# Will this change to a Trainium2 kernel pass its check?

The kernel runs 3 model parts in a row (gte, moonl, ernie) on the 8 cores of one Trainium2 chip. It is written with Tile and Bass and kept as a source tree under src/, which a build step joins into one file. The check builds it, runs it in the instruction-level simulator with the race detector on, and compares the outputs with a reference. The source before the change passes.

## The change

~~~diff
--- a/src/common/attention.py
+++ b/src/common/attention.py
@@ -27,6 +27,7 @@
             mix(n - 2)
         if i < len(ahead):
             score(ahead[i])
+        a.beside_pe(n)
     for n in (last - 1, last):
         pe.wait_ge(s.p, a.t0 + n + 1)
         mix(n)
@@ -48,6 +49,7 @@
             for out, cols in a.weights(h, i):
                 last = act.activation(out, a.bank_t(h, i)[:, cols], ACT.Exp, scale=a.scale)
             last.then_inc(s.p, 1)
+            a.beside_act(a.t * h + i)
 def dve(k, a):
     dve, s = k.nc.vector, k.s
     def maxima(n):
--- a/src/common/norms.py
+++ b/src/common/norms.py
@@ -1,7 +1,7 @@
 from src.common import warm
 from src.common.isa import ACT, ALU, cast, spread
 TABLES = "natural_log_exp_and_others"
-X1M, X1S, X1, X1F, Y0, H, Y0S, H2, EH6, EH2 = range(1, 11)
+X1M, X1S, X1, X1F, Y0, H, H2, Y0S, EH6, EH2 = range(1, 11)
 def colsum(nc, out, ones, src, tiles, start=True, stop=True):
     for j, t in enumerate(tiles):
         last = nc.tensor.matmul(out, ones, src[:, t, :], start=start and j == 0, stop=stop and j == len(tiles) - 1)
--- a/src/common/sems.py
+++ b/src/common/sems.py
@@ -7,7 +7,7 @@
     "zb", "nz", "ns", "nc", "nq", "ng", "nl", "nr", "nt", "no",
     "mtd", "op", "gt", "up", "ga", "hd", "dn", "pt", "su",
     "ro", "mt8", "mtp", "mtc", "lt", "la", "lx", "lz", "ltt", "rk", "rq", "qx", "lp", "kn", "ke", "qo_d", "qo_a", "ko", "rx", "y1", "y3",
-    "fh", "fg", "fa", "fd", "fp", "fs", "mz",
+    "fx", "fh", "fg", "fa", "fd", "fp", "fs", "mz",
     "kp", "kev_a", "kev_d", "ep", "er", "em", "ew", "en", "er3", "ex", "eh", "ed", "ef", "ey",
     "rwp", "rw", "rwa",
     "hi", "xa", "xx1", "xs1", "xps", "xp1_1", "xp1_2", "xp1_3", "l0", "xk", "xl", "xn", "xr", "xm", "xx2", "xp2_1", "xp2_2", "xp2_3", "l1", "l1b", "xf1", "xp3_1", "xp3_2", "xp3_3", "xo", "xh", "x2A", "xf", "sent",
--- a/src/ernie/attn.py
+++ b/src/ernie/attn.py
@@ -7,7 +7,6 @@
     return k.bank.f32(b, COLS * n).rearrange("p (t c) -> p t c", c=COLS)
 def pe(k):
     pe, e, s = k.nc.tensor, k.e, k.s
-    landed(k, pe, "vc")
     pe.wait_ge(s.er, 3)
     new = k.bank.f32(5, COLS)
     for j in range(SEQ):
@@ -32,6 +31,7 @@
     for t in range(NK):
         last = pe.matmul(k.bank.f32(4, COLS), k.c.ones[:], e.pT[:, t, :], start=t == 0, stop=t == NK - 1)
     last.then_inc(s.ep, 1)
+    landed(k, pe, "vc")
     for j in range(SEQ):
         k.fill(1)
         for t in range(NK):
--- a/src/ernie/keys.py
+++ b/src/ernie/keys.py
@@ -1,28 +1,29 @@
 from src.common.stream import landed
 GROUPS = [list(range(g, min(g + 4, 66))) for g in range(0, 66, 4)]
-EARLY, LATE = range(8), range(8, len(GROUPS))
-ON_DVE = (0, 2, 4, 6, 9, 12, 15)
+EARLY, BESIDE, LATE = range(5), range(5, 13), range(13, len(GROUPS))
+ON_DVE = (0, 2, 4, 13, 15)
 ON_ACT = tuple(g for g in range(len(GROUPS)) if g not in ON_DVE)
+HALF = 8
 def bank(k, g):
-    return k.bank.f32(((4, 5, 6, 7) if g in EARLY else (2, 3, 4, 7))[g % 4], 128 * len(GROUPS[g]))
-def copied(k, engine, g):
-    for sem, groups in ((k.s.kev_d, ON_DVE), (k.s.kev_a, ON_ACT)):
-        if g in groups:
-            engine.wait_ge(sem, groups.index(g) + 1)
-def gates(gate, s, part):
-    return [gate(sem, sum(g <= part[-1] for g in groups)) for sem, groups in ((s.kev_d, ON_DVE), (s.kev_a, ON_ACT))]
+    return k.bank.f32(3 if g in BESIDE else (4, 5, 6, 7)[g % 4] if g in EARLY else (2, 3, 4, 7)[g - LATE[0]], 128 * len(GROUPS[g]))
+def before(g):
+    return g - 1 if g in BESIDE[1:] else {EARLY[4]: EARLY[0], LATE[1]: BESIDE[-1]}.get(g)
+def gates(gate, s, n):
+    return [gate(sem, sum(g < n for g in groups)) for sem, groups in ((s.kev_d, ON_DVE), (s.kev_a, ON_ACT))]
 def pe(k, part):
     pe, e, s = k.nc.tensor, k.e, k.s
-    if part[0] == 0:
-        landed(k, pe, "kc")
-        pe.wait_ge(s.lx, 1)
-        pe.wait_ge(s.lz, 1)
-        pe.wait_ge(s.rw, 1)
-    if part[0] == LATE[0]:
-        landed(k, pe, "kc2")
     for g in part:
-        if g - 4 in (EARLY if g in EARLY else LATE):
-            copied(k, pe, g - 4)
+        if g == EARLY[0]:
+            landed(k, pe, "kc")
+            pe.wait_ge(s.lx, 1)
+            pe.wait_ge(s.lz, 1)
+            pe.wait_ge(s.rw, 1)
+        if g == HALF:
+            landed(k, pe, "kc2")
+        if before(g) is not None:
+            for sem, groups in ((s.kev_d, ON_DVE), (s.kev_a, ON_ACT)):
+                if before(g) in groups:
+                    pe.wait_ge(sem, groups.index(before(g)) + 1)
         for x, n in enumerate(GROUPS[g]):
             last = pe.matmul(bank(k, g)[:, 128 * x : 128 * x + 128], e.kc[:, n // 11, n % 11, :], k.c.id[:], start=True, stop=True)
         last.then_inc(s.kp, 1)
--- a/src/ernie/oproj.py
+++ b/src/ernie/oproj.py
@@ -16,7 +16,7 @@
             last = pe.matmul(out(k)[:, m, :], e.ewo[:, g, m * 128 : m * 128 + 128], e.emix[:, g::8], start=g == 0, stop=g == 7)
     last.then_inc(s.ep, 1)
     k.fill(48)
-    pe.wait_ge(s.nq, 7)
+    pe.wait_ge(s.nq, 8)
     for t in range(8):
         last = pe.matmul(k.bank.f32(5, 3), k.c.ones[:], e.esq2[:, t, :], start=t == 0, stop=t == 7)
     last.then_inc(s.ns, 1)
@@ -34,8 +34,8 @@
     act, e, s = k.nc.scalar, k.e, k.s
     act.wait_ge(s.ex, 3)
     act.activation(e.esq2[:], e.ex2[:], ACT.Square).then_inc(s.nq, 1)
-    act.wait_ge(s.ns, 10)
-    act_rstd(k, k.bank.f32(5, 3), 1024, k.c.eps[:, 1:2], 6, e.ers2[:])
+    act.wait_ge(s.ns, 11)
+    act_rstd(k, k.bank.f32(5, 3), 1024, k.c.eps[:, 1:2], 7, e.ers2[:])
 def dve(k):
     dve, e, s = k.nc.vector, k.e, k.s
     dve.wait_ge(s.ep, OUT)
@@ -47,8 +47,8 @@
     dve.wait_ge(s.ex, 3)
     dve.tensor_tensor(e.exg2[:], e.ex2[:], cast(col(k, "ernie_g_m"), 3), op=ALU.mult).then_inc(s.ng, 1)
     dve.tensor_copy(e.x2A[:, 0, :], e.ex2[:].rearrange("p t n -> p (t n)")).then_inc(s.ef, 1)
-    dve.wait_ge(s.ng, 7)
-    dve.wait_ge(s.nr, 7)
+    dve.wait_ge(s.ng, 8)
+    dve.wait_ge(s.nr, 8)
     dve.tensor_tensor(e.eh2[:], e.exg2[:], spread(e.ers2[:], 1, 8), op=ALU.mult).then_inc(s.no, 1)
 def dve_rows(k):
     dve, e, s = k.nc.vector, k.e, k.s
--- a/src/ernie/qkv.py
+++ b/src/ernie/qkv.py
@@ -7,11 +7,11 @@
     act, e, s = k.nc.scalar, k.e, k.s
     act.wait_ge(s.y3, 1)
     act.activation(e.esq[:], e.x6[:], ACT.Square).then_inc(s.nq, 1)
-    act.wait_ge(s.ns, 9)
-    act_rstd(k, k.bank.f32(7, 6), 1024, k.c.eps[:, 1:2], 5, e.ers[:])
+    act.wait_ge(s.ns, 10)
+    act_rstd(k, k.bank.f32(7, 6), 1024, k.c.eps[:, 1:2], 6, e.ers[:])
 def pe(k):
     pe, e, s = k.nc.tensor, k.e, k.s
-    pe.wait_ge(s.nq, 6)
+    pe.wait_ge(s.nq, 7)
     for t in range(8):
         last = pe.matmul(k.bank.f32(7, 6).rearrange("p (s n) -> p s n", s=2), k.c.ones[:], e.esq[:, :, t, :], start=t == 0, stop=t == 7)
     last.then_inc(s.ns, 1)
@@ -34,8 +34,8 @@
     dve, e, s = k.nc.vector, k.e, k.s
     dve.wait_ge(s.y3, 1)
     dve.tensor_tensor(e.exg[:], e.x6[:], spread(cast(col(k, "ernie_g_a"), 3), 1, 2), op=ALU.mult).then_inc(s.ng, 1)
-    dve.wait_ge(s.ng, 6)
-    dve.wait_ge(s.nr, 6)
+    dve.wait_ge(s.ng, 7)
+    dve.wait_ge(s.nr, 7)
     dve.tensor_tensor(e.eh6[:], e.exg[:], spread(e.ers[:].rearrange("p (s n) -> p s n", s=2), 2, 8), op=ALU.mult).then_inc(s.no, 1)
 def dve_turn(k):
     dve, e, s = k.nc.vector, k.e, k.s
--- a/src/gte/attn.py
+++ b/src/gte/attn.py
@@ -34,7 +34,8 @@
     def normal(h):
         return g.mix[:, :, 64 * h : 64 * h + 64], bank_v(h)[:, :, 0:64], bank_v(h)[:, :, 64], g.rc[:, h % 2, :]
     return SimpleNamespace(tiles=TILES, t=5, slots=2, m0=0, t0=0, h0=0, scores=scores, scores_t=scores_t, values=values, bank_m=bank_m, bank_t=bank_t,
-                           weights=lambda h, i: weights(g, h, i), scale=SCALE, mx=g.mx, diag=g.diag, normal=normal)
+                           weights=lambda h, i: weights(g, h, i), scale=SCALE, mx=g.mx, diag=g.diag, normal=normal,
+                           beside_pe=lambda n: None, beside_act=lambda n: None)
 def pe(k, a):
     k.nc.tensor.wait_ge(k.s.rp, 15)
     k.nc.tensor.wait_ge(k.s.vv, 3)
--- a/src/gte/oproj.py
+++ b/src/gte/oproj.py
@@ -11,7 +11,7 @@
     pe, g, s = k.nc.tensor, k.g, k.s
     landed(k, pe, "gwo")
     pe.wait_ge(s.pcd, 3)
-    warm.keep(k, 13, 5)
+    warm.keep(k, 6, 5)
     pe.wait_ge(s.xa, 2 * GOT)
     blocks = [(half, j) for half in range(2) for j in range(4)]
     for half, j in blocks:
@@ -32,7 +32,7 @@
     norms.ln_pe_mean(k, [(s.zb, 1, g.zb[:])], mean)
     warm.keep(k, 4, 5)
     norms.ln_pe_squares(k, 0, 0, g.sq[:], squares)
-    warm.keep(k, 13, 5)
+    warm.keep(k, 6, 5)
 def turned(k):
     return k.bank.bf(2, 480).rearrange("p (t n) -> p t n", t=6)
 def act(k):
--- a/src/gte/side.py
+++ b/src/gte/side.py
@@ -2,6 +2,7 @@
 from src.common.consts import col
 from src.common.exchange import GOT
 from src.common.isa import ALU
+from src.ernie import keys
 from src.gte.config import CFG, HIDDEN, SIDE
 COLS = 4 * SIDE
 RUN, PART, SUMS = 5, 4, 3
@@ -60,24 +61,25 @@
     k.nc.vector.wait_ge(k.s.su, SUMS + 3)
     norms.ln_dve_sum(k, k.g.x1F[:], received(k)[:, 2], k.g.zbS[:], k.g.zS[:])
 def sums(k):
-    return k.bank.f32(0, SIDE), k.bank.f32(0, SIDE, at=SIDE)
+    return k.bank.f32(2, SIDE), k.bank.f32(7, SIDE)
 def pe_mean(k):
-    k.nc.tensor.wait_ge(k.s.dg, 16)
+    k.nc.tensor.wait_ge(k.s.kev_a, len(keys.ON_ACT))
+    k.nc.tensor.wait_ge(k.s.kev_d, len(keys.ON_DVE))
     norms.ln_pe_mean(k, [(k.s.zb, 3, k.g.zbS[:])], sums(k)[0])
 def dve_center(k):
-    norms.ln_dve_center(k, 2, 1, k.g.zS[:], k.g.cS[:], sums(k)[0])
+    norms.ln_dve_center(k, 2, 3, k.g.zS[:], k.g.cS[:], sums(k)[0])
 def act_squares(k):
     norms.ln_act_squares(k, 2, k.g.cS[:], k.g.sqS[:])
 def pool_gain(k):
-    norms.ln_pool(k, 2, 1, k.g.cS[:], k.g.xgS[:], col(k, "gte_g_m"))
+    norms.ln_pool(k, 2, 3, k.g.cS[:], k.g.xgS[:], col(k, "gte_g_m"))
 def pe_squares(k):
-    norms.ln_pe_squares(k, 2, 1, k.g.sqS[:], sums(k)[1])
+    norms.ln_pe_squares(k, 2, 3, k.g.sqS[:], sums(k)[1])
 def act_rstd(k):
-    norms.ln_act_rstd(k, 2, 1, 768, k.g.rsS[:], sums(k)[1], k.c.eps[:, 0:1])
+    norms.ln_act_rstd(k, 2, 3, 768, k.g.rsS[:], sums(k)[1], k.c.eps[:, 0:1])
 def dve_out(k):
-    norms.ln_dve_out(k, 2, 1, k.g.cS[:], k.g.xgS[:], k.g.rsS[:], col(k, "gte_b_m"), ((k.g.y0S[:], slice(0, SIDE)),))
+    norms.ln_dve_out(k, 2, 3, k.g.cS[:], k.g.xgS[:], k.g.rsS[:], col(k, "gte_b_m"), ((k.g.y0S[:], slice(0, SIDE)),))
 def turned(k):
-    return k.bank.bf(6, 768, rows=(0, SIDE))
+    return k.bank.bf(3, 768, rows=(0, SIDE))
 def pe_rows(k):
     pe, s = k.nc.tensor, k.s
     pe.wait_ge(s.no, norms.Y0S)
--- a/src/moonl/attn.py
+++ b/src/moonl/attn.py
@@ -1,11 +1,12 @@
 from types import SimpleNamespace
 from src.common import attention, exchange
 from src.common.exchange import SENT
+from src.ernie import keys
 from src.moonl.config import BLOCKS, SCALE
 def describe(k):
     nc, m = k.nc, k.m
     def bank_m(n):
-        return k.bank.f32(n % 4, 128 * (n % 4 + 1))
+        return k.bank.f32(n % 3, 128 * (n % 4 + 1))
     def bank_t(h, b):
         return k.bank.f32(4 + b % 2, 512 - 128 * b)
     def scores(n):
@@ -30,8 +31,9 @@
         return last
     def normal(h):
         return m.mix[:, :, 64 * h : 64 * h + 64], bank_v(h)[:, :, 0:64], bank_v(h)[:, :, 64], m.mrc[:, h]
-    return SimpleNamespace(tiles=((0, 1, 2, 3), (4, 5, 6, 7)), t=4, slots=4, m0=8, t0=15, h0=3, scores=scores, scores_t=scores_t, values=values, bank_m=bank_m, bank_t=bank_t,
-                           weights=weights, scale=SCALE, mx=m.mmx, diag=m.mdiag, normal=normal)
+    return SimpleNamespace(tiles=((0, 1, 2, 3), (4, 5, 6, 7)), t=4, slots=3, m0=8, t0=15, h0=3, scores=scores, scores_t=scores_t, values=values, bank_m=bank_m, bank_t=bank_t,
+                           weights=weights, scale=SCALE, mx=m.mmx, diag=m.mdiag, normal=normal,
+                           beside_pe=lambda n: keys.pe(k, keys.BESIDE[n : n + 1]), beside_act=lambda n: keys.act(k, keys.BESIDE[n : n + 1]))
 def pe(k, a):
     pe, s = k.nc.tensor, k.s
     pe.wait_ge(s.ke, 2)
--- a/src/moonl/first.py
+++ b/src/moonl/first.py
@@ -1,10 +1,12 @@
 from src.common import exchange
+from src.common.consts import col
 from src.common.exchange import GOT
-from src.common.isa import ALU, BF, spread
-from src.common.norms import TABLES
+from src.common.isa import ALU, BF, cast, spread
+from src.common.norms import TABLES, rms_act, rms_pe
 from src.common.stream import landed
-from src.ernie import keys
+from src.gte import side
 from src.moonl.config import CFG, FIRST, HIDDEN
+from src.moonl.inp import x
 SLOT = (1, 0, 2, 3)
 OWN = SLOT.index(0)
 N = 8 * FIRST
@@ -17,14 +19,28 @@
     return k.bank.f32(6, 8 * COLS).rearrange("p (m b n) -> p b m n", m=8, b=len(SLOT))
 def columns(ap):
     return ap.rearrange("p (t n) -> p t n", t=8)
-def dve_copy(k):
-    k.nc.vector.tensor_copy(columns(residual(k)[:, OWN]), k.m.x2[:, :, 0:FIRST]).then_inc(k.s.fh, 1)
+def own(k):
+    return columns(residual(k)[:, OWN])
+def dve_residual(k, out):
+    dve = k.nc.vector
+    for a, b in ((0, 6), (6, 8)):
+        dve.tensor_tensor(own(k)[:, a:b], out[:, a:b, 0:FIRST], x(k, a, b - 1)[:, :, 0:FIRST], op=ALU.add).then_inc(k.s.fx, 1)
+def act_norm(k):
+    act, m, s = k.nc.scalar, k.m, k.s
+    act.wait_ge(s.fx, 2)
+    rms_act(k, 2, 1, own(k), columns(m.fsq[:]), m.frs[:], k.bank.f32(6, FIRST), 8, k.c.eps[:, 1:2])
+def pe_squares(k):
+    rms_pe(k, 2, 1, columns(k.m.fsq[:]), k.bank.f32(6, FIRST), range(8))
 def dve_norm(k):
-    m, s = k.m, k.s
-    k.nc.vector.tensor_tensor(normed(k)[:, OWN], m.xg2[:, :, 0:FIRST], spread(m.rs2[:, 0:FIRST], 1, 8), op=ALU.mult).then_inc(s.fh, 1)
+    dve, m, s = k.nc.vector, k.m, k.s
+    dve.wait_ge(s.fx, 2)
+    dve.tensor_tensor(columns(m.fxg[:]), own(k), cast(col(k, "moonl_g_m"), FIRST), op=ALU.mult).then_inc(s.ng, 1)
+    dve.wait_ge(s.ng, 4)
+    dve.wait_ge(s.nr, 4)
+    dve.tensor_tensor(normed(k)[:, OWN], columns(m.fxg[:]), spread(m.frs[:], 1, 8), op=ALU.mult).then_inc(s.fh, 1)
 def pool_send(k):
     m, s = k.m, k.s
-    k.nc.gpsimd.wait_ge(s.fh, 2)
+    k.nc.gpsimd.wait_ge(s.fh, 1)
     exchange.to_die(k, [(x, m.hF[:, SLOT.index(x)], m.hF[:, OWN], s.xf1) for x in range(1, 4)], s.sent)
 def pool_clear(k):
     k.nc.gpsimd.wait_ge(k.s.op, 1)
@@ -33,9 +49,7 @@
     pe, m, s = k.nc.tensor, k.m, k.s
     for name in ("mwg", "mwu", "mwd"):
         landed(k, pe, name)
-    pe.wait_ge(s.kev_a, len(keys.ON_ACT))
-    pe.wait_ge(s.kev_d, len(keys.ON_DVE))
-    pe.wait_ge(s.fh, 2)
+    pe.wait_ge(s.fh, 1)
     pe.wait_ge(s.xf1, 3 * GOT)
     for w, b in ((m.mwg, 4), (m.mwu, 5)):
         out = k.bank.f32(b, len(HIDDEN) * COLS).rearrange("p (f b n) -> p f b n", f=len(HIDDEN), b=len(SLOT))
@@ -43,6 +57,7 @@
             for t in range(8):
                 last = pe.matmul(out[:, f], w[:, t, first : first + 128], normed(k)[:, :, t, :], start=t == 0, stop=t == 7)
         last.then_inc(s.fg, 1)
+    side.pe_squares(k)
     pe.wait_ge(s.fa, 2)
     out = k.bank.f32(6, 8 * COLS).rearrange("p (m c) -> p m c", m=8)
     for f in range(len(HIDDEN)):
@@ -50,13 +65,16 @@
             last = pe.matmul(out[:, i], m.mwd[:, f, i * 128 : i * 128 + 128], m.fhid[:, f, :], start=f == 0 and i == 0, stop=f == len(HIDDEN) - 1 and i == 7)
         k.fill(1)
     last.then_inc(s.fd, 1)
-    k.fill(24)
+    k.fill(20)
+    side.pe_rows(k)
 def act(k):
     act, m, s = k.nc.scalar, k.m, k.s
     act.preload_act_table(CFG.FUNC)
+    side.act_squares(k)
     act.wait_ge(s.fg, 1)
     act.activation(m.fact[:], k.bank.f32(4, len(HIDDEN) * COLS), CFG.FUNC).then_inc(s.fa, 1)
     act.preload_act_table_set(TABLES)
+    side.act_rstd(k)
 def dve(k):
     dve, m, s = k.nc.vector, k.m, k.s
     dve.wait_ge(s.fg, 2)
@@ -68,6 +86,7 @@
         b = SLOT.index(x)
         dve.tensor_tensor(columns(m.fu[:, j]), columns(residual(k)[:, b]), down(k)[:, b], op=ALU.add).then_inc(s.fs, 1)
     flat = lambda ap: ap.rearrange("p j n -> p (j n)")
+    side.dve_out(k)
     for x in range(1, 4):
         dve.wait_ge(s.fs, x + 1)
         dve.wait_ge((s.xp3_1, s.xp3_2, s.xp3_3)[x - 1], 2 * GOT if x == 3 else GOT)
@@ -79,4 +98,5 @@
     two, three = SLOT.index(2), SLOT.index(3)
     exchange.to_die(k, [(1, m.frecv[:, 0], m.fpart[:, 0:2], s.xp3_1), (2, m.frecv[:, 1], m.fpart[:, two : three + 1], s.xp3_2),
                         (3, m.frecv[:, 2, 0], m.fpart[:, three], s.xp3_3), (3, m.frecv[:, 2, 1], m.fpart[:, two], s.xp3_3)], s.s_f2)
+    side.pool_rows(k)
 
--- a/src/moonl/oproj.py
+++ b/src/moonl/oproj.py
@@ -15,11 +15,7 @@
     landed(k, pe, "mwo")
     pe.wait_ge(s.dg, 16)
     pe.wait_ge(s.nm, 5)
-    keys.pe(k, keys.LATE[0:3])
-    side.pe_mean(k)
-    keys.pe(k, keys.LATE[3:6])
-    side.pe_squares(k)
-    keys.pe(k, keys.LATE[6:9])
+    keys.pe(k, keys.LATE)
     pe.wait_ge(s.xm, GOT)
     for r in range(8):
         last = pe.transpose(k.bank.bf(6, 512)[:, 64 * r : 64 * r + 64], m.mixR[:, r, :], k.c.id[:64, :64])
@@ -30,44 +26,34 @@
         for r in range(8):
             last = pe.matmul(out(k)[:, j, :], m.mwo[:, r, j * 128 : j * 128 + 128], m.mixT[:, r, :], start=r == 0, stop=r == 7)
     last.then_inc(s.op, 1)
-    warm.keep(k, 2, 5)
-    side.pe_rows(k)
-    rms_pe(k, 3, 1, m.sq2[:], k.bank.f32(1, 64), range(8))
-    warm.keep(k, 7, 5)
+    first.pe_squares(k)
+    rms_pe(k, 2, 2, m.sq2[:], k.bank.f32(1, 64), range(8))
+    side.pe_mean(k)
+    warm.keep(k, 4, 5)
 def act(k):
-    m = k.m
-    keys.act(k, keys.LATE[0:3])
-    side.act_squares(k)
-    keys.act(k, keys.LATE[3:6])
-    side.act_rstd(k)
-    keys.act(k, keys.LATE[6:9])
-    k.nc.scalar.wait_ge(k.s.mtd, 3)
-    k.nc.scalar.copy(m.mixT[:].rearrange("p r n -> p (r n)"), k.bank.bf(6, 512)).then_inc(k.s.mtd, 1)
-    k.nc.scalar.wait_ge(k.s.rx, 2)
-    rms_act(k, 3, 1, m.x2[:], m.sq2[:], m.rs2[:], k.bank.f32(1, 64), 8, k.c.eps[:, 1:2])
+    m, s = k.m, k.s
+    keys.act(k, keys.LATE)
+    k.nc.scalar.wait_ge(s.mtd, 3)
+    k.nc.scalar.copy(m.mixT[:].rearrange("p r n -> p (r n)"), k.bank.bf(6, 512)).then_inc(s.mtd, 1)
+    first.act_norm(k)
+    k.nc.scalar.wait_ge(s.rx, 2)
+    rms_act(k, 2, 2, m.x2[:], m.sq2[:], m.rs2[:], k.bank.f32(1, 64), 8, k.c.eps[:, 1:2])
 def dve(k):
     dve, m, s = k.nc.vector, k.m, k.s
+    keys.dve(k, keys.LATE)
     side.dve_total(k)
-    keys.dve(k, keys.LATE[0:3])
-    side.dve_center(k)
-    keys.dve(k, keys.LATE[3:6])
-    side.dve_out(k)
-    keys.dve(k, keys.LATE[6:9])
     dve.wait_ge(s.op, 2)
+    first.dve_residual(k, out(k))
     for a, b in ((0, 5), (6, 7)):
         dve.tensor_tensor(m.x2[:, a : b + 1], out(k)[:, a : b + 1], x(k, a, b), op=ALU.add).then_inc(s.rx, 1)
+    first.dve_norm(k)
     dve.wait_ge(s.rx, 2)
     dve.tensor_tensor(m.xg2[:], m.x2[:], cast(col(k, "moonl_g_m"), 64), op=ALU.mult).then_inc(s.ng, 1)
-    first.dve_copy(k)
-    dve.wait_ge(s.ng, 5)
-    dve.wait_ge(s.nr, 5)
-    first.dve_norm(k)
-    rms_dve(k, 3, 1, m.xg2[:], m.rs2[:], m.h2[:, 0])
-    side.dve_rows(k)
+    rms_dve(k, 2, 2, m.xg2[:], m.rs2[:], m.h2[:, 0])
+    side.dve_center(k)
 def pool(k):
+    first.pool_send(k)
     side.pool_gain(k)
-    first.pool_send(k)
     k.nc.gpsimd.wait_ge(k.s.no, H2)
     exchange.to_die(k, [(x, k.m.h2[:, x], k.m.h2[:, 0], k.s.xx2) for x in range(1, 4)], k.s.sent)
-    side.pool_rows(k)
 
--- a/src/moonl/plan.py
+++ b/src/moonl/plan.py
@@ -21,5 +21,6 @@
         **stack(ACT["mpart"][0], ACT["mrecv"][0], ("sq2", (P, 8, 64), BF)), **stack(ACT["mrecv"][0], ACT["y1T"][0], ("mixT", (P, 8, 64), BF))}
 FIRST = stack(BEYOND, BEYOND + 768 + 1536, ("hF", (P, 4, 36), F32), ("frecv", (P, 3, 2, 24), BF), ("fact", (P, 72), F32), ("fhid", (P, 6, 12), BF), ("fpart", (P, 4, 24), BF), ("fu", (P, 2, 24), F32))
 FIRST_END = FIRST["fu"][0] + 192
-PLAN = {**KEEP, **MLP, **OUT, **IN, **ATT, **ACT, **LATE, **FIRST}
+FIRST_NORM = stack(FIRST["fact"][0], FIRST["fhid"][0], ("fsq", (P, 24), BF), ("fxg", (P, 24), F32), ("frs", (P, 3), F32))
+PLAN = {**KEEP, **MLP, **OUT, **IN, **ATT, **ACT, **LATE, **FIRST, **FIRST_NORM}
 
--- a/src/schedule.py
+++ b/src/schedule.py
@@ -31,14 +31,14 @@
 from src.moonl import rows as m_rows
 def loads(k):
     s, gate = k.s, stream.gate
-    out_w, gate_up, keys, queries = m_loads.out_w(k), m_loads.gate_up_w(k), e_loads.keys(k), e_loads.queries(k)
+    out_w, gate_up, down_w, keys, queries = m_loads.out_w(k), m_loads.gate_up_w(k), m_loads.down_w(k), e_loads.keys(k), e_loads.queries(k)
     items = g_loads.own(k) + m_loads.queries(k)
     items += [gate(s.s_mix, 2 * SENT)] + m_loads.latent(k) + out_w[:1]
-    items += [gate(s.s_x1, 3 * SENT)] + out_w[1:] + gate_up[:4]
-    items += [gate(s.s_part, 3 * SENT), gate(s.gt, 4)] + gate_up[4:] + keys[:3]
-    items += [gate(s.s_lat, 4 * SENT), gate(s.up, 4)] + keys[3:] + [gate(s.mz, 1)] + m_loads.down_w(k) + e_loads.key_value_w(k)
-    items += [gate(s.s_mmix, SENT)] + e_keys.gates(gate, s, e_keys.EARLY) + queries[:2]
-    items += e_keys.gates(gate, s, e_keys.LATE) + queries[2:]
+    items += [gate(s.s_x1, 3 * SENT)] + out_w[1:] + gate_up[:6]
+    items += [gate(s.s_part, 3 * SENT), gate(s.gt, 4)] + gate_up[6:] + keys[:3] + [gate(s.mz, 1)] + down_w[:1]
+    items += [gate(s.s_lat, 4 * SENT), gate(s.up, 4)] + keys[3:] + down_w[1:] + e_loads.key_value_w(k)
+    items += e_keys.gates(gate, s, e_keys.HALF) + queries[:1]
+    items += [gate(s.s_mmix, SENT)] + queries[1:2] + e_keys.gates(gate, s, len(e_keys.GROUPS)) + queries[2:]
     last = [gate(s.vp, 4), gate(s.s_f2, 4 * SENT)] + e_loads.values(k) + e_loads.out_w(k)
     return items, last + e_loads.gate_w(k) + e_loads.up_w(k) + e_loads.down_w(k)
 def sp(k):
@@ -164,6 +164,7 @@
     m_oproj.dve(k)
     m_first.dve(k)
     e_qkv.dve(k)
+    g_side.dve_rows(k)
     m_mlp.dve_up(k, (0,))
     e_qkv.dve_turn(k)
     e_attn.dve(k)
~~~

## Review

The change moves ernie key groups 5 to 12 beside the moonl attention and renumbers the norm indices. In which order do the engines of lines 108 to 187 of src/schedule.py run the touched functions?

~~~text
$ cat -n src/schedule.py | sed -n '108,187p'
108	    m_proj.pe(k)
109	    g_rows.pe(k)
110	    g_side.pe_down(k)
111	    e_keys.pe(k, e_keys.EARLY)
112	    m_lift.pe(k)
113	    m_attn.pe(k, k.ma)
114	    m_oproj.pe(k)
115	    k.fill.give(m_mlp.steps(k))
116	    m_first.pe(k)
117	    e_qkv.pe(k)
118	    e_attn.pe(k)
119	    e_oproj.pe(k)
120	    e_mlp.pe(k)
121	    m_rows.pe(k)
122	    e_mlp.finish_pe(k)
123	def act(k):
124	    consts.act_loads(k)
125	    k.nc.scalar.preload_act_table_set("natural_log_exp_and_others")
126	    g_turn.act(k)
127	    g_qkv.act(k)
128	    attention.act(k, k.ga)
129	    g_turn.act_own(k)
130	    g_oproj.act(k)
131	    g_mlp.act(k)
132	    m_inp.act(k)
133	    m_proj.act(k)
134	    g_side.act_parts(k)
135	    e_keys.act(k, e_keys.EARLY)
136	    m_lift.act(k)
137	    attention.act(k, k.ma)
138	    m_oproj.act(k)
139	    m_first.act(k)
140	    e_qkv.act(k)
141	    m_mlp.act_up(k, (0,))
142	    e_attn.act(k)
143	    m_mlp.act_up(k, (1, 2))
144	    e_oproj.act(k)
145	    m_mlp.act_parts(k, (0, 1, 2))
146	    e_mlp.act(k)
147	    m_rows.act(k)
148	    e_mlp.finish_act(k)
149	def dve(k):
150	    k.pid_dve = k.nc.vector.partition_id()
151	    g_turn.dve(k)
152	    g_qkv.dve(k)
153	    attention.dve(k, k.ga)
154	    params.dve(k)
155	    g_oproj.dve(k)
156	    g_mlp.dve(k)
157	    m_inp.dve(k)
158	    g_side.dve_hidden(k)
159	    m_proj.dve(k)
160	    g_rows.dve(k)
161	    e_keys.dve(k, e_keys.EARLY)
162	    m_lift.dve(k)
163	    attention.dve(k, k.ma)
164	    m_oproj.dve(k)
165	    m_first.dve(k)
166	    e_qkv.dve(k)
167	    m_mlp.dve_up(k, (0,))
168	    e_qkv.dve_turn(k)
169	    e_attn.dve(k)
170	    e_attn.dve_mix(k)
171	    m_mlp.dve_up(k, (1, 2))
172	    e_oproj.dve(k)
173	    e_oproj.dve_rows(k)
174	    m_mlp.dve_sum(k, (0, 1))
175	    e_oproj.dve_all(k)
176	    m_mlp.dve_sum(k, (2,))
177	    m_mlp.dve_last(k)
178	    e_mlp.dve(k)
179	    m_rows.dve(k)
180	    m_rows.dve_land(k)
181	    e_mlp.finish_dve(k)
182	def run(tc, ins, outs):
183	    nc = tc.nc
184	    k = SimpleNamespace(tc=tc, nc=nc, ins=ins, outs=outs, s=sems.make(tc), bank=arena.Banks(nc), tables=consts.tables(nc), fill=fill.Fill())
185	    k.c, k.g, k.m, k.e = (arena.place(nc, p) for p in (consts.PLAN, g_plan.PLAN, m_plan.PLAN, e_plan.PLAN))
186	    s = k.s
187	    k.ga, k.ma = g_attn.describe(k), m_attn.describe(k)
~~~

Lines 108 to 181 of src/schedule.py gave the order: side.dve_rows moves after e_qkv.dve. How do the two number arguments of the norm helpers in src/common/norms.py map onto nq, ns, nr, ng and no counts?

~~~text
$ cat -n src/common/norms.py | sed -n '1,62p'
1	from src.common import warm
2	from src.common.isa import ACT, ALU, cast, spread
3	TABLES = "natural_log_exp_and_others"
4	X1M, X1S, X1, X1F, Y0, H, Y0S, H2, EH6, EH2 = range(1, 11)
5	def colsum(nc, out, ones, src, tiles, start=True, stop=True):
6	    for j, t in enumerate(tiles):
7	        last = nc.tensor.matmul(out, ones, src[:, t, :], start=start and j == 0, stop=stop and j == len(tiles) - 1)
8	    return last
9	def act_rstd(k, total, count, eps, n, rs):
10	    act, s = k.nc.scalar, k.s
11	    act.activation(rs, total, ACT.Ln, bias=eps, scale=1.0 / count).then_inc(s.nl, 1)
12	    act.wait_ge(s.nl, n + 1)
13	    act.activation(rs, rs, ACT.Exp, scale=-0.5).then_inc(s.nr, 1)
14	def ln_pe_mean(k, srcs, out):
15	    for j, (sem, count, view) in enumerate(srcs):
16	        k.nc.tensor.wait_ge(sem, count)
17	        last = colsum(k.nc, out, k.c.ones[:], view, range(view.shape[1]), j == 0, j == len(srcs) - 1)
18	    last.then_inc(k.s.ns, 1)
19	def ln_pe_squares(k, ln, rms, sq, out):
20	    k.nc.tensor.wait_ge(k.s.nq, ln + rms + 1)
21	    colsum(k.nc, out, k.c.ones[:], sq, range(sq.shape[1])).then_inc(k.s.ns, 1)
22	def ln_act_squares(k, ln, c, sq):
23	    k.nc.scalar.wait_ge(k.s.nc, ln + 1)
24	    k.nc.scalar.activation(sq, c, ACT.Square).then_inc(k.s.nq, 1)
25	def ln_act_rstd(k, ln, rms, count, rs, out, eps):
26	    k.nc.scalar.wait_ge(k.s.ns, 2 * ln + rms + 2)
27	    act_rstd(k, out, count, eps, ln + rms, rs)
28	def ln_pool(k, ln, rms, c, xg, gain):
29	    pool, s = k.nc.gpsimd, k.s
30	    pool.wait_ge(s.nc, ln + 1)
31	    pool.tensor_tensor(xg, c, cast(gain, c.shape[2]), op=ALU.mult).then_inc(s.ng, 1)
32	def ln_dve_sum(k, a, b, zb, z):
33	    k.nc.vector.tensor_tensor(zb, a, b, op=ALU.add).then_inc(k.s.zb, 1)
34	    k.nc.vector.tensor_tensor(z, a, b, op=ALU.add).then_inc(k.s.nz, 1)
35	def ln_dve_center(k, ln, rms, z, c, total):
36	    dve, s = k.nc.vector, k.s
37	    n = z.shape[1]
38	    dve.wait_ge(s.ns, 2 * ln + rms + 1)
39	    dve.wait_ge(s.nz, ln + 1)
40	    dve.scalar_tensor_tensor(c, spread(total, 1, n), -1.0 / (128 * n), z, op0=ALU.mult, op1=ALU.add).then_inc(s.nc, 1)
41	def ln_dve_out(k, ln, rms, c, xg, rs, bias, outs):
42	    dve, s = k.nc.vector, k.s
43	    dve.wait_ge(s.ng, ln + rms + 1)
44	    dve.wait_ge(s.nr, ln + rms + 1)
45	    dve.tensor_tensor(c, xg, spread(rs, 1, c.shape[1]), op=ALU.mult).then_inc(s.nt, 1)
46	    dve.wait_ge(s.nt, ln + 1)
47	    for out, cols in outs:
48	        dve.tensor_tensor(out, c[:, :, cols], cast(bias, out.shape[2]), op=ALU.add).then_inc(s.no, 1)
49	def rms_act(k, ln, rms, x, sq, rs, psum, tiles, eps):
50	    act, s = k.nc.scalar, k.s
51	    act.activation(sq, x, ACT.Square).then_inc(s.nq, 1)
52	    act.wait_ge(s.ns, 2 * ln + rms + 1)
53	    act_rstd(k, psum, 128 * tiles, eps, ln + rms, rs)
54	def rms_pe(k, ln, rms, sq, psum, tiles):
55	    nc, s = k.nc, k.s
56	    nc.tensor.wait_ge(s.nq, ln + rms + 1)
57	    colsum(nc, psum, k.c.ones[:], sq, tiles).then_inc(s.ns, 1)
58	def rms_dve(k, ln, rms, xg, rs, out):
59	    dve, s = k.nc.vector, k.s
60	    dve.wait_ge(s.ng, ln + rms + 1)
61	    dve.wait_ge(s.nr, ln + rms + 1)
62	    dve.tensor_tensor(out, xg, spread(rs, 1, xg.shape[1]), op=ALU.mult).then_inc(s.no, 1)
~~~

src/common/norms.py lines 5 to 62 gave the wait formulas from which the renumbered counts follow. In src/common/attention.py, in which order do PE, ACT and DVE score, wait and evacuate, so that the inserted key transposes can be placed?

~~~text
$ cat -n src/common/attention.py | sed -n '1,70p'
1	from src.common.isa import ACT, ALU, AX, cast
2	def pe(k, a):
3	    pe, s = k.nc.tensor, k.s
4	    def score(n):
5	        if n >= a.slots:
6	            pe.wait_ge(s.rd, a.m0 + n - a.slots + 1)
7	        a.scores(n).then_inc(s.sm, 1)
8	    def mix(n):
9	        h, i = divmod(n, a.t)
10	        if i == 0 and h >= 2:
11	            pe.wait_ge(s.nm, a.h0 + h - 1)
12	        last = a.values(h, i)
13	        if i == a.t - 1:
14	            last.then_inc(s.pv, 1)
15	    for n in a.tiles[0]:
16	        score(n)
17	    last = len(a.tiles) * a.t - 1
18	    for n in range(last + 1):
19	        h, i = divmod(n, a.t)
20	        ahead = a.tiles[h + 1] if h + 1 < len(a.tiles) else ()
21	        if n >= 2:
22	            pe.wait_ge(s.p, a.t0 + n - 1)
23	        if i == 0:
24	            pe.wait_ge(s.dg, a.m0 + a.tiles[h][-1] + 1)
25	        a.scores_t(h, i).then_inc(s.st, 1)
26	        if n >= 2:
27	            mix(n - 2)
28	        if i < len(ahead):
29	            score(ahead[i])
30	    for n in (last - 1, last):
31	        pe.wait_ge(s.p, a.t0 + n + 1)
32	        mix(n)
33	def pool(k, a):
34	    pool, s = k.nc.gpsimd, k.s
35	    for n in range(a.tiles[-1][-1] + 1):
36	        rows = a.bank_m(n).shape[0]
37	        if rows < 128:
38	            pool.wait_ge(s.dg, a.m0 + n)
39	        pool.wait_ge(s.rd, a.m0 + n + 1)
40	        pool.tensor_scalar(a.diag[:rows, n, :rows], k.c.id[:rows, :rows], a.mx[:rows, n : n + 1], -1.0, op0=ALU.mult, op1=ALU.mult).then_inc(s.dg, 1)
41	def act(k, a):
42	    act, s = k.nc.scalar, k.s
43	    for h in range(len(a.tiles)):
44	        if h >= 2:
45	            act.wait_ge(s.pv, a.h0 + h - 1)
46	        for i in range(a.t):
47	            act.wait_ge(s.st, a.t0 + a.t * h + i + 1)
48	            for out, cols in a.weights(h, i):
49	                last = act.activation(out, a.bank_t(h, i)[:, cols], ACT.Exp, scale=a.scale)
50	            last.then_inc(s.p, 1)
51	def dve(k, a):
52	    dve, s = k.nc.vector, k.s
53	    def maxima(n):
54	        ps = a.bank_m(n)
55	        rows = ps.shape[0]
56	        dve.wait_ge(s.sm, a.m0 + n + 1)
57	        dve.tensor_reduce(a.mx[:rows, n : n + 1], ps, axis=AX.X, op=ALU.max).then_inc(s.rd, 1)
58	    def normal(h):
59	        out, mixed, sums, recip = a.normal(h)
60	        dve.wait_ge(s.pv, a.h0 + h + 1)
61	        dve.reciprocal(recip, sums).then_inc(s.ls, 1)
62	        dve.wait_ge(s.ls, a.h0 + h + 1)
63	        dve.tensor_tensor(out, mixed, cast(recip, mixed.shape[-1]), op=ALU.mult).then_inc(s.nm, 1)
64	    for h, tiles in enumerate(a.tiles):
65	        for n in tiles:
66	            maxima(n)
67	        if h >= 2:
68	            normal(h - 2)
69	    for h in range(max(0, len(a.tiles) - 2), len(a.tiles)):
70	        normal(h)
~~~

src/common/attention.py lines 2 to 50 showed PE waiting on rd, p and dg, so bank 3 and group 5 to 12 copies sit between known waits. Open hazards: bank sharing, FIRST bytes, norm counts, fill steps. What does src/moonl/first.py do?

~~~text
$ cat -n src/moonl/first.py | sed -n '8,81p'
8	SLOT = (1, 0, 2, 3)
9	OWN = SLOT.index(0)
10	N = 8 * FIRST
11	COLS = len(SLOT) * FIRST
12	def normed(k):
13	    return k.m.hF[:, :, 0 : N // 2].bitcast(BF).rearrange("p b (t n) -> p b t n", t=8)
14	def residual(k):
15	    return k.m.hF[:, :, N // 2 : N // 2 + N]
16	def down(k):
17	    return k.bank.f32(6, 8 * COLS).rearrange("p (m b n) -> p b m n", m=8, b=len(SLOT))
18	def columns(ap):
19	    return ap.rearrange("p (t n) -> p t n", t=8)
20	def dve_copy(k):
21	    k.nc.vector.tensor_copy(columns(residual(k)[:, OWN]), k.m.x2[:, :, 0:FIRST]).then_inc(k.s.fh, 1)
22	def dve_norm(k):
23	    m, s = k.m, k.s
24	    k.nc.vector.tensor_tensor(normed(k)[:, OWN], m.xg2[:, :, 0:FIRST], spread(m.rs2[:, 0:FIRST], 1, 8), op=ALU.mult).then_inc(s.fh, 1)
25	def pool_send(k):
26	    m, s = k.m, k.s
27	    k.nc.gpsimd.wait_ge(s.fh, 2)
28	    exchange.to_die(k, [(x, m.hF[:, SLOT.index(x)], m.hF[:, OWN], s.xf1) for x in range(1, 4)], s.sent)
29	def pool_clear(k):
30	    k.nc.gpsimd.wait_ge(k.s.op, 1)
31	    k.nc.gpsimd.memset(k.m.mwd[:, 5], 0.0).then_inc(k.s.mz, 1)
32	def pe(k):
33	    pe, m, s = k.nc.tensor, k.m, k.s
34	    for name in ("mwg", "mwu", "mwd"):
35	        landed(k, pe, name)
36	    pe.wait_ge(s.kev_a, len(keys.ON_ACT))
37	    pe.wait_ge(s.kev_d, len(keys.ON_DVE))
38	    pe.wait_ge(s.fh, 2)
39	    pe.wait_ge(s.xf1, 3 * GOT)
40	    for w, b in ((m.mwg, 4), (m.mwu, 5)):
41	        out = k.bank.f32(b, len(HIDDEN) * COLS).rearrange("p (f b n) -> p f b n", f=len(HIDDEN), b=len(SLOT))
42	        for f, first in enumerate(HIDDEN):
43	            for t in range(8):
44	                last = pe.matmul(out[:, f], w[:, t, first : first + 128], normed(k)[:, :, t, :], start=t == 0, stop=t == 7)
45	        last.then_inc(s.fg, 1)
46	    pe.wait_ge(s.fa, 2)
47	    out = k.bank.f32(6, 8 * COLS).rearrange("p (m c) -> p m c", m=8)
48	    for f in range(len(HIDDEN)):
49	        for i in range(8):
50	            last = pe.matmul(out[:, i], m.mwd[:, f, i * 128 : i * 128 + 128], m.fhid[:, f, :], start=f == 0 and i == 0, stop=f == len(HIDDEN) - 1 and i == 7)
51	        k.fill(1)
52	    last.then_inc(s.fd, 1)
53	    k.fill(24)
54	def act(k):
55	    act, m, s = k.nc.scalar, k.m, k.s
56	    act.preload_act_table(CFG.FUNC)
57	    act.wait_ge(s.fg, 1)
58	    act.activation(m.fact[:], k.bank.f32(4, len(HIDDEN) * COLS), CFG.FUNC).then_inc(s.fa, 1)
59	    act.preload_act_table_set(TABLES)
60	def dve(k):
61	    dve, m, s = k.nc.vector, k.m, k.s
62	    dve.wait_ge(s.fg, 2)
63	    dve.wait_ge(s.fa, 1)
64	    dve.tensor_tensor(m.fhid[:].rearrange("p f c -> p (f c)"), m.fact[:], k.bank.f32(5, len(HIDDEN) * COLS), op=ALU.mult).then_inc(s.fa, 1)
65	    dve.wait_ge(s.fd, 1)
66	    dve.tensor_copy(m.fpart[:].rearrange("p b (m n) -> p b m n", m=8), down(k)).then_inc(s.fp, 1)
67	    for j, x in enumerate((0, 1)):
68	        b = SLOT.index(x)
69	        dve.tensor_tensor(columns(m.fu[:, j]), columns(residual(k)[:, b]), down(k)[:, b], op=ALU.add).then_inc(s.fs, 1)
70	    flat = lambda ap: ap.rearrange("p j n -> p (j n)")
71	    for x in range(1, 4):
72	        dve.wait_ge(s.fs, x + 1)
73	        dve.wait_ge((s.xp3_1, s.xp3_2, s.xp3_3)[x - 1], 2 * GOT if x == 3 else GOT)
74	        out = k.e.x6[:].rearrange("p j t n -> p (j t n)") if x == 3 else flat(m.fu[:])
75	        dve.tensor_tensor(out, flat(m.fu[:]), flat(m.frecv[:, x - 1]), op=ALU.add).then_inc(s.y3 if x == 3 else s.fs, 1)
76	def pool(k):
77	    m, s = k.m, k.s
78	    k.nc.gpsimd.wait_ge(s.fp, 1)
79	    two, three = SLOT.index(2), SLOT.index(3)
80	    exchange.to_die(k, [(1, m.frecv[:, 0], m.fpart[:, 0:2], s.xp3_1), (2, m.frecv[:, 1], m.fpart[:, two : three + 1], s.xp3_2),
81	                        (3, m.frecv[:, 2, 0], m.fpart[:, three], s.xp3_3), (3, m.frecv[:, 2, 1], m.fpart[:, two], s.xp3_3)], s.s_f2)
~~~

src/moonl/first.py lines 12 to 81 showed hF, fact and fhid readers and bank 6 reuse. Which semaphores order turned, pe_rows, dve_rows and pool_rows in the last lines of src/gte/side.py?

~~~text
$ cat -n src/gte/side.py | sed -n '79,95p'
79	def turned(k):
80	    return k.bank.bf(6, 768, rows=(0, SIDE))
81	def pe_rows(k):
82	    pe, s = k.nc.tensor, k.s
83	    pe.wait_ge(s.no, norms.Y0S)
84	    for t in range(6):
85	        last = pe.transpose(turned(k)[:, t * 128 : t * 128 + 128], k.g.y0S[:, t, :], k.c.id[:])
86	    last.then_inc(s.rwp, 1)
87	def dve_rows(k):
88	    dve, g, s = k.nc.vector, k.g, k.s
89	    dve.wait_ge(s.rwp, 2)
90	    dve.tensor_copy(g.rows[64:80], turned(k)).then_inc(s.rw, 1)
91	    dve.wait_ge(s.rw, 2)
92	    dve.tensor_copy(g.land0[:, 0, :], g.rows[:]).then_inc(s.rw, 1)
93	def pool_rows(k):
94	    k.nc.gpsimd.wait_ge(k.s.rw, 2)
95	    exchange.to_first(k, [k.g.land0[64:80, r, :] for r in range(8)], k.g.rows[64:80], k.s.l0)
~~~

How does src/ernie/keys.py split ACT and DVE copies and their waits before the change?

~~~text
$ cat -n src/ernie/keys.py | sed -n '1,38p'
1	from src.common.stream import landed
2	GROUPS = [list(range(g, min(g + 4, 66))) for g in range(0, 66, 4)]
3	EARLY, LATE = range(8), range(8, len(GROUPS))
4	ON_DVE = (0, 2, 4, 6, 9, 12, 15)
5	ON_ACT = tuple(g for g in range(len(GROUPS)) if g not in ON_DVE)
6	def bank(k, g):
7	    return k.bank.f32(((4, 5, 6, 7) if g in EARLY else (2, 3, 4, 7))[g % 4], 128 * len(GROUPS[g]))
8	def copied(k, engine, g):
9	    for sem, groups in ((k.s.kev_d, ON_DVE), (k.s.kev_a, ON_ACT)):
10	        if g in groups:
11	            engine.wait_ge(sem, groups.index(g) + 1)
12	def gates(gate, s, part):
13	    return [gate(sem, sum(g <= part[-1] for g in groups)) for sem, groups in ((s.kev_d, ON_DVE), (s.kev_a, ON_ACT))]
14	def pe(k, part):
15	    pe, e, s = k.nc.tensor, k.e, k.s
16	    if part[0] == 0:
17	        landed(k, pe, "kc")
18	        pe.wait_ge(s.lx, 1)
19	        pe.wait_ge(s.lz, 1)
20	        pe.wait_ge(s.rw, 1)
21	    if part[0] == LATE[0]:
22	        landed(k, pe, "kc2")
23	    for g in part:
24	        if g - 4 in (EARLY if g in EARLY else LATE):
25	            copied(k, pe, g - 4)
26	        for x, n in enumerate(GROUPS[g]):
27	            last = pe.matmul(bank(k, g)[:, 128 * x : 128 * x + 128], e.kc[:, n // 11, n % 11, :], k.c.id[:], start=True, stop=True)
28	        last.then_inc(s.kp, 1)
29	def take(k, engine, copy, sem, groups, part):
30	    for g in part:
31	        if g in groups:
32	            engine.wait_ge(k.s.kp, g + 1)
33	            first = GROUPS[g][0]
34	            copy(k.e.kT[:, first : first + len(GROUPS[g])].rearrange("p t n -> p (t n)"), bank(k, g)).then_inc(sem, 1)
35	def act(k, part):
36	    take(k, k.nc.scalar, k.nc.scalar.copy, k.s.kev_a, ON_ACT, part)
37	def dve(k, part):
38	    take(k, k.nc.vector, k.nc.vector.tensor_copy, k.s.kev_d, ON_DVE, part)
~~~

Which banks and waits do the fill steps of src/moonl/mlp.py use?

~~~text
$ cat -n src/moonl/mlp.py | sed -n '1,39p'
1	from src.common import exchange, mlp, norms
2	from src.common.exchange import GOT
3	from src.common.isa import ALU
4	from src.moonl.config import CFG
5	G0, D0, P0, U0 = 4, 5, 4, 6
6	def steps(k):
7	    pe, m, s = k.nc.tensor, k.m, k.s
8	    pe.wait_ge(s.no, norms.H2)
9	    pe.wait_ge(s.xx2, 3 * GOT)
10	    for g in range(len(CFG.GROUPS)):
11	        yield from mlp.up_steps(k, CFG, m.h2[:], m.mwg, m.mwu, g, G0)
12	    yield from mlp.down_steps(k, CFG, m.mhid, m.mwd, G0)
13	def act_up(k, groups, back=True):
14	    k.nc.scalar.preload_act_table(CFG.FUNC)
15	    for g in groups:
16	        mlp.up_act(k, CFG, k.m.mact, g, G0)
17	    if back:
18	        k.nc.scalar.preload_act_table_set(norms.TABLES)
19	def act_parts(k, runs):
20	    for j in runs:
21	        mlp.part_act(k, CFG, k.m.mpart, j, D0)
22	def dve_up(k, groups):
23	    for g in groups:
24	        mlp.up_dve(k, CFG, k.m.mact, k.m.mhid, g, G0)
25	def dve_sum(k, runs):
26	    m, s = k.m, k.s
27	    mlp.sum_dve(k, CFG, m.x2[:].rearrange("p t n -> p (t n)"), m.mrecv, m.mu[:], (s.xp2_1, s.xp2_2, s.xp2_3), D0, U0, runs)
28	def dve_last(k):
29	    dve, m, s = k.nc.vector, k.m, k.s
30	    x = CFG.ORDER[2]
31	    dve.wait_ge(s.su, U0 + 3)
32	    dve.wait_ge((s.xp2_1, s.xp2_2, s.xp2_3)[x - 1], GOT)
33	    dve.tensor_tensor(m.y1T[:].rearrange("p t n -> p (t n)"), m.mu[:], m.mrecv[:, x - 1], op=ALU.add).then_inc(s.y1, 1)
34	def pool(k, runs):
35	    m, s = k.m, k.s
36	    for j in runs:
37	        x = CFG.ORDER[j]
38	        k.nc.gpsimd.wait_ge(s.pt, P0 + j + 1)
39	        exchange.to_die(k, [(x, m.mrecv[:, x - 1], m.mpart[:, x - 1], (s.xp2_1, s.xp2_2, s.xp2_3)[x - 1])], s.s_mpart)
~~~

How do the shared steps of src/common/mlp.py wait and which banks and semaphores do they touch?

~~~text
$ cat -n src/common/mlp.py | sed -n '1,68p'
1	from src.common.isa import ALU
2	SLOTS = 4
3	def bank(k, cfg, b, j):
4	    n = SLOTS * cfg.TOK
5	    return k.bank.f32(b, n, at=j * n)
6	def whole(k, cfg, b, g):
7	    return k.bank.f32(b, len(cfg.GROUPS[g]) * SLOTS * cfg.TOK)
8	def out(k, cfg, slot):
9	    return k.bank.f32(cfg.DOWN + slot, cfg.KT * cfg.TOK)
10	def up_steps(k, cfg, xp, wg, wu, g, g0):
11	    pe, s = k.nc.tensor, k.s
12	    if g >= 2:
13	        pe.wait_ge(s.hd, g0 + g - 1)
14	    for w, b, sem in ((wg, g % 2, s.gt), (wu, 2 + g % 2, s.up)):
15	        for j, f in enumerate(cfg.GROUPS[g]):
16	            first = cfg.TILES[f]
17	            dst = bank(k, cfg, b, j).rearrange("p (s n) -> p s n", s=SLOTS)
18	            for t in range(cfg.KT):
19	                last = pe.matmul(dst, w[:, t, first : first + 128], xp[:, :, t, :], start=t == 0, stop=t == cfg.KT - 1)
20	                if t == cfg.KT - 1 and f == cfg.GROUPS[g][-1]:
21	                    last.then_inc(sem, 1)
22	                yield
23	def up_act(k, cfg, buf, g, g0):
24	    act, s = k.nc.scalar, k.s
25	    src = whole(k, cfg, g % 2, g)
26	    act.wait_ge(s.gt, g0 + g + 1)
27	    if g >= 2:
28	        act.wait_ge(s.hd, g0 + g - 1)
29	    act.activation(buf[:, g % 2, : src.shape[1]], src, cfg.FUNC).then_inc(s.ga, 1)
30	def up_dve(k, cfg, buf, hid, g, g0):
31	    dve, s = k.nc.vector, k.s
32	    src, tiles = whole(k, cfg, 2 + g % 2, g), cfg.GROUPS[g]
33	    dve.wait_ge(s.up, g0 + g + 1)
34	    dve.wait_ge(s.ga, g0 + g + 1)
35	    dst = hid[:, tiles[0] : tiles[-1] + 1, :].rearrange("p m n -> p (m n)")
36	    dve.tensor_tensor(dst, buf[:, g % 2, : src.shape[1]], src, op=ALU.mult).then_inc(s.hd, 1)
37	def down_steps(k, cfg, hid, wd, g0):
38	    pe, s = k.nc.tensor, k.s
39	    for slot in cfg.ORDER:
40	        ps = out(k, cfg, slot)
41	        for g, tiles in enumerate(cfg.GROUPS):
42	            if slot == cfg.ORDER[0]:
43	                pe.wait_ge(s.hd, g0 + (max(g + 1, len(cfg.GROUPS) - 1) if cfg.DOWN < 4 else g + 1))
44	            for f in tiles:
45	                for m in range(cfg.KT):
46	                    last = pe.matmul(ps[:, m * cfg.TOK : (m + 1) * cfg.TOK], wd[:, f, m * 128 : (m + 1) * 128], hid[:, f, slot * cfg.TOK : (slot + 1) * cfg.TOK],
47	                                     start=f == 0 and m == 0, stop=f == len(cfg.TILES) - 1 and m == cfg.KT - 1)
48	                    if f == len(cfg.TILES) - 1 and m == cfg.KT - 1:
49	                        last.then_inc(s.dn, 1)
50	                    yield
51	def part_act(k, cfg, part, j, d0):
52	    act, s = k.nc.scalar, k.s
53	    x = cfg.ORDER[j]
54	    act.wait_ge(s.dn, d0 + j + 1)
55	    act.copy(part[:, x - 1], out(k, cfg, x)).then_inc(s.pt, 1)
56	def sum_dve(k, cfg, x, recv, u, arrived, d0, u0, runs=range(SLOTS - 1)):
57	    dve, s = k.nc.vector, k.s
58	    for j in runs:
59	        if j == 2:
60	            dve.wait_ge(s.dn, d0 + SLOTS)
61	            dve.wait_ge(s.su, u0 + 2)
62	            dve.tensor_tensor(u, u, out(k, cfg, 0), op=ALU.add).then_inc(s.su, 1)
63	            return
64	        slot = cfg.ORDER[j]
65	        dve.wait_ge(arrived[slot - 1], 16)
66	        if j:
67	            dve.wait_ge(s.su, u0 + j)
68	        dve.tensor_tensor(u, u if j else x, recv[:, slot - 1], op=ALU.add).then_inc(s.su, 1)
~~~

Which banks, fills and waits does src/ernie/qkv.py put between side.pe_rows and the moved side.dve_rows?

~~~text
$ cat -n src/ernie/qkv.py | sed -n '1,48p'
1	from src.common.consts import col
2	from src.common.isa import ACT, ALU, cast, spread
3	from src.common.norms import EH6, act_rstd
4	from src.common.stream import landed
5	from src.ernie.config import PROJ, SWAP
6	def act(k):
7	    act, e, s = k.nc.scalar, k.e, k.s
8	    act.wait_ge(s.y3, 1)
9	    act.activation(e.esq[:], e.x6[:], ACT.Square).then_inc(s.nq, 1)
10	    act.wait_ge(s.ns, 9)
11	    act_rstd(k, k.bank.f32(7, 6), 1024, k.c.eps[:, 1:2], 5, e.ers[:])
12	def pe(k):
13	    pe, e, s = k.nc.tensor, k.e, k.s
14	    pe.wait_ge(s.nq, 6)
15	    for t in range(8):
16	        last = pe.matmul(k.bank.f32(7, 6).rearrange("p (s n) -> p s n", s=2), k.c.ones[:], e.esq[:, :, t, :], start=t == 0, stop=t == 7)
17	    last.then_inc(s.ns, 1)
18	    k.fill(6)
19	    for name in ("ewk", "ewv", "ewq"):
20	        landed(k, pe, name)
21	    pe.wait_ge(s.no, EH6)
22	    ps = k.bank.f32(4, 60).rearrange("p (j s n) -> p j s n", j=10, s=2)
23	    for j in range(10):
24	        w, first = ((e.ewq, 128 * j), (e.ewk, 0), (e.ewv, 0))[max(0, j - 7)]
25	        for t in range(8):
26	            last = pe.matmul(ps[:, j], w[:, t, first : first + 128], e.eh6[:, :, t, :], start=t == 0, stop=t == 7)
27	            k.fill.beat(t, 5)
28	    last.then_inc(s.ep, 1)
29	    k.fill(3)
30	    pe.wait_ge(s.er, 1)
31	    pe.matmul(k.bank.f32(5, 54), k.c.swap_f[:], e.qk[:, 0:9].rearrange("p j n -> p (j n)"), start=True, stop=True).then_inc(s.ep, 1)
32	    k.fill(2)
33	def dve(k):
34	    dve, e, s = k.nc.vector, k.e, k.s
35	    dve.wait_ge(s.y3, 1)
36	    dve.tensor_tensor(e.exg[:], e.x6[:], spread(cast(col(k, "ernie_g_a"), 3), 1, 2), op=ALU.mult).then_inc(s.ng, 1)
37	    dve.wait_ge(s.ng, 6)
38	    dve.wait_ge(s.nr, 6)
39	    dve.tensor_tensor(e.eh6[:], e.exg[:], spread(e.ers[:].rearrange("p (s n) -> p s n", s=2), 2, 8), op=ALU.mult).then_inc(s.no, 1)
40	def dve_turn(k):
41	    dve, e, s = k.nc.vector, k.e, k.s
42	    dve.wait_ge(s.ep, PROJ)
43	    dve.tensor_copy(e.qk[:].rearrange("p j n -> p (j n)"), k.bank.f32(4, 60)).then_inc(s.er, 1)
44	    dve.wait_ge(s.er, 1)
45	    dve.tensor_scalar(e.et[:], e.qk[:, 0:9], k.c.ecs[:, 0:1], None, op0=ALU.mult).then_inc(s.er, 1)
46	    dve.wait_ge(s.er, 2)
47	    dve.wait_ge(s.ep, SWAP)
48	    dve.scalar_tensor_tensor(e.eq6[:].rearrange("p j n -> p (j n)"), k.bank.f32(5, 54), k.c.ecs[:, 1:2], e.et[:].rearrange("p j n -> p (j n)"), op0=ALU.mult, op1=ALU.add).then_inc(s.er, 1)
~~~

Which lines of src/ call k.fill, so that the number of steps before each PE wait can be summed, and what does each call give?

~~~text
$ grep -rnE 'fill\(|\.give\(|steps|class Fill|yield|finish' src
src/gte/mlp.py:20:        fill.run(mlp.up_steps(k, CFG, g.x1M[:], g.wg, g.wu, j, 0))
src/gte/mlp.py:21:    down = mlp.down_steps(k, CFG, g.hid, g.wd, 0)
src/gte/qkv.py:84:def pool_fill(k):
src/ernie/mlp.py:47:def finish_pe(k):
src/ernie/mlp.py:60:def finish_dve(k):
src/ernie/mlp.py:68:def finish_act(k):
src/ernie/attn.py:18:            k.fill(1)
src/ernie/attn.py:22:    k.fill(6)
src/ernie/attn.py:25:    k.fill(4)
src/ernie/attn.py:30:    k.fill(5)
src/ernie/attn.py:36:        k.fill(1)
src/ernie/qkv.py:18:    k.fill(6)
src/ernie/qkv.py:29:    k.fill(3)
src/ernie/qkv.py:32:    k.fill(2)
src/ernie/oproj.py:18:    k.fill(48)
src/ernie/oproj.py:23:    k.fill(24)
src/moonl/first.py:51:        k.fill(1)
src/moonl/first.py:53:    k.fill(24)
src/moonl/mlp.py:6:def steps(k):
src/moonl/mlp.py:11:        yield from mlp.up_steps(k, CFG, m.h2[:], m.mwg, m.mwu, g, G0)
src/moonl/mlp.py:12:    yield from mlp.down_steps(k, CFG, m.mhid, m.mwd, G0)
src/schedule.py:60:    g_qkv.pool_fill(k)
src/schedule.py:115:    k.fill.give(m_mlp.steps(k))
src/schedule.py:122:    e_mlp.finish_pe(k)
src/schedule.py:148:    e_mlp.finish_act(k)
src/schedule.py:181:    e_mlp.finish_dve(k)
src/common/mlp.py:10:def up_steps(k, cfg, xp, wg, wu, g, g0):
src/common/mlp.py:22:                yield
src/common/mlp.py:37:def down_steps(k, cfg, hid, wd, g0):
src/common/mlp.py:50:                    yield
src/common/fill.py:1:def run(steps):
src/common/fill.py:2:    for _ in steps:
src/common/fill.py:4:def some(steps, n):
src/common/fill.py:6:        next(steps)
src/common/fill.py:7:class Fill:
src/common/fill.py:9:        self.give(iter(()))
src/common/fill.py:10:    def give(self, steps):
src/common/fill.py:11:        self.steps, self.taken = steps, 0
src/common/fill.py:14:            self.taken += next(self.steps, self) is not self
src/common/fill.py:20:        run(self.steps)
~~~

Bank 2 is closed by src/moonl/mlp.py steps running after side.pe_squares; bank 3 holds turned until er 1 in src/ernie/qkv.py line 30, provided fewer than 49 steps run. How many steps does fill.beat(t, 5) give in src/common/fill.py?

~~~text
$ cat -n src/common/fill.py | sed -n '1,20p'
1	def run(steps):
2	    for _ in steps:
3	        pass
4	def some(steps, n):
5	    for _ in range(n):
6	        next(steps)
7	class Fill:
8	    def __init__(self):
9	        self.give(iter(()))
10	    def give(self, steps):
11	        self.steps, self.taken = steps, 0
12	    def __call__(self, n):
13	        for _ in range(n):
14	            self.taken += next(self.steps, self) is not self
15	    def beat(self, i, every):
16	        self(i % every == every - 1)
17	    def to(self, n):
18	        self(n - self.taken)
19	    def rest(self):
20	        run(self.steps)
~~~

fill.beat gives one step per j, so 26+6+10+3=45 steps stand before er 1. Which remote sends and group tuples does src/ show?

~~~text
$ grep -rnE 'exchange\.to_|GROUPS|\.wo[AB]\b|[gk]\.w[qkv]\b|s\.op, 1|def x\(' src
src/gte/side.py:25:    k.nc.scalar.wait_ge(k.s.gt, len(CFG.GROUPS) + 1)
src/gte/side.py:29:    dve.wait_ge(s.up, len(CFG.GROUPS) + 1)
src/gte/side.py:30:    dve.wait_ge(s.ga, len(CFG.GROUPS) + 1)
src/gte/side.py:34:    pe.wait_ge(s.hd, len(CFG.GROUPS) + 1)
src/gte/side.py:48:    exchange.to_die(k, [(x, g.psumS[:, x - 1], g.partS[:, x - 1], s.xps) for x in range(1, 4)], s.sent)
src/gte/side.py:95:    exchange.to_first(k, [k.g.land0[64:80, r, :] for r in range(8)], k.g.rows[64:80], k.s.l0)
src/gte/config.py:7:GROUPS = [(0, 1), (2, 3), (4, 5)]
src/gte/config.py:11:CFG = SimpleNamespace(KT=KT, TOK=MAIN, TILES=HIDDEN, GROUPS=GROUPS, FUNC=FUNC, DOWN=4, ORDER=(1, 2, 3, 0))
src/gte/mlp.py:19:    for j in range(len(CFG.GROUPS)):
src/gte/mlp.py:34:    for j in range(len(CFG.GROUPS)):
src/gte/mlp.py:46:    for j in range(len(CFG.GROUPS)):
src/gte/mlp.py:60:        exchange.to_die(k, [(x, g.psum[:, x - 1], g.part[:, x - 1], arrived)], s.s_part)
src/gte/attn.py:47:        exchange.to_all(k, k.g.recv[24 * part : 24 + 16 * part], k.g.mix[64 * part : 64 * part + 64, 0:x], k.s.xa, k.s.s_mix, "rearrange",
src/gte/rows.py:14:    exchange.to_first(k, [k.g.land0[0:64, r, :] for r in range(8)], k.g.rows[0:64], k.s.l0)
src/gte/loads.py:16:    out = pieces("gwo", g.woA[:], wo[0:128], 2)
src/gte/loads.py:17:    out += [load("gwo", g.woB[64 * x : 64 * x + 64], wo[128:192, x::2]) for x in range(2)]
src/gte/qkv.py:41:                last = pe.matmul(v_bank(k, i)[:, j], g.xT[:, t, tile * 128 : tile * 128 + 128], g.wv[:, t, :], start=False, stop=t == 5)
src/gte/oproj.py:27:            w = g.woA[:, j] if j < 4 else g.woB[:, j - 4]
src/gte/oproj.py:29:    last.then_inc(s.op, 1)
src/gte/oproj.py:53:    dve.wait_ge(s.op, 1)
src/gte/oproj.py:63:        exchange.to_die(k, [(x, t[:, x], t[:, 0], arrived) for x in range(1, 4)], sent)
src/ernie/mlp.py:46:    exchange.to_first(k, [e.parts[:, r, :] for r in range(8)], e.epart[:], s.xf)
src/ernie/oproj.py:65:    exchange.to_partner(k, e.xoR[:], e.xoS[:], s.xo, s.sent)
src/ernie/oproj.py:67:    exchange.to_all(k, e.h2R[:], e.hrow[:], s.xh, s.sent, "repeat", "R i n -> S (i R) n")
src/ernie/oproj.py:68:    exchange.to_first(k, [e.x2A[:, r, :] for r in range(8)], flat(e.ex2), s.x2A)
src/ernie/keys.py:2:GROUPS = [list(range(g, min(g + 4, 66))) for g in range(0, 66, 4)]
src/ernie/keys.py:3:EARLY, LATE = range(8), range(8, len(GROUPS))
src/ernie/keys.py:5:ON_ACT = tuple(g for g in range(len(GROUPS)) if g not in ON_DVE)
src/ernie/keys.py:7:    return k.bank.f32(((4, 5, 6, 7) if g in EARLY else (2, 3, 4, 7))[g % 4], 128 * len(GROUPS[g]))
src/ernie/keys.py:26:        for x, n in enumerate(GROUPS[g]):
src/ernie/keys.py:33:            first = GROUPS[g][0]
src/ernie/keys.py:34:            copy(k.e.kT[:, first : first + len(GROUPS[g])].rearrange("p t n -> p (t n)"), bank(k, g)).then_inc(sem, 1)
src/moonl/proj.py:72:    exchange.to_all(k, m.krA[64:96], m.krT[64:96, :], s.xk, s.s_lat, "repeat", "R p f -> S p R f")
src/moonl/proj.py:74:    exchange.to_all(k, m.latA[:].rearrange("p r t n -> p r (t n)"), m.latT[:].rearrange("p t n -> p (t n)"), s.xl, s.s_lat, "repeat", "R p f -> S p R f")
src/moonl/proj.py:76:    exchange.to_all(k, m.qA[0:64], m.qn[:], s.xn, s.s_lat, "rearrange", "R (h d) S n -> S d R (h n)", h=2)
src/moonl/proj.py:78:    exchange.to_all(k, m.qA[64:96], m.qr[:].rearrange("p x h n -> p x (h n)"), s.xr, s.s_lat, "rearrange", "R (S d) x c -> S (x d) R c", d=16)
src/moonl/first.py:28:    exchange.to_die(k, [(x, m.hF[:, SLOT.index(x)], m.hF[:, OWN], s.xf1) for x in range(1, 4)], s.sent)
src/moonl/first.py:30:    k.nc.gpsimd.wait_ge(k.s.op, 1)
src/moonl/first.py:80:    exchange.to_die(k, [(1, m.frecv[:, 0], m.fpart[:, 0:2], s.xp3_1), (2, m.frecv[:, 1], m.fpart[:, two : three + 1], s.xp3_2),
src/moonl/config.py:5:GROUPS = [(0, 1), (2, 3), (4, 5)]
(56 lines in all)
~~~

With these groups, step 49 is the first to write bank 3. Whether Square lies in the set of CFG.FUNC was not shown and stays open. Does the changed kernel pass the check?

## Verdict

1. The change puts key groups 5 to 12 in bank 3 beside moonl attention, reorders the norms and lets side work run during first.py and qkv.py.
2. Bank 3: scores now rotate over banks 0 to 2 with rd waits; groups 6 to 12 wait for the preceding copy, which ACT makes after weights PE has already fed, so no cycle. LATE follows dg 16 and nm 5; pe_mean waits for every copy.
3. Counts: norms.py formulas give ns 6, 7, 8, 9, 10, 11 and nq, nr, ng 4 to 8; pool's ng 6 follows nc 3, and no is H2, Y0S, EH6.
4. Bytes: fsq, fxg, frs take 192 of fact's 288 bytes and are read before fh.
5. Weightiest: turned in bank 3 against fill steps. Before er 1 there are 26+6+10+3=45 steps; step 49 is the first to write bank 3, and er 1 follows dve_rows on DVE. Step 32, which dve_up needs, is reached.
6. Open, weighed low: Square under CFG.FUNC's table.

Forecast: passes.

## The check

~~~text
tile_stack_gte_moonl_ernie.py: 46 modules, 2100 lines
Relative error of output 0 in the simulator: 3.686e-03
Relative error of output 1 in the simulator: 6.474e-03
Relative error of output 2 in the simulator: 8.267e-03
1 passed
~~~

## What the pass rests on

The check passed, with relative errors of at most 8.267e-03, so no hazard fired; the Square question was not answered by its own message. With k.fill(20) ahead of side.pe_rows, 45 steps stand before er 1, and step 49 is the first into bank 3. Does restoring 24 let PE reach bank 3 before dve_rows has read it?

The 20 in k.fill(20) of src/moonl/first.py keeps step 49, the first matmul of group 1 into bank 3, behind the er 1 wait in src/ernie/qkv.py, which follows dve_rows on DVE. With 24 the sum before that wait is 6+24+6+10+3=49, so PE writes columns 0 to 255 of bank 3, where side.turned lies, with nothing ordering it after the DVE copy of turned to g.rows. The race detector should report PE's write against that read.

~~~diff
--- a/src/moonl/first.py
+++ b/src/moonl/first.py
@@ -65,7 +65,7 @@
             last = pe.matmul(out[:, i], m.mwd[:, f, i * 128 : i * 128 + 128], m.fhid[:, f, :], start=f == 0 and i == 0, stop=f == len(HIDDEN) - 1 and i == 7)
         k.fill(1)
     last.then_inc(s.fd, 1)
-    k.fill(20)
+    k.fill(24)
     side.pe_rows(k)
 def act(k):
     act, m, s = k.nc.scalar, k.m, k.s
~~~

Data race: the detector should raise RaceCondition on PSUM bank 3 between the matmul of src/common/mlp.py line 19 on PE and the tensor_copy of dve_rows in src/gte/side.py on DVE.

~~~text
tile_stack_gte_moonl_ernie.py: 46 modules, 2100 lines
E   concourse.bass_interp.WorkerRaceCondition: Worker process crashed during simulation: 1 (exit code 1), 2 (exit code 1), 3 (exit code 1), 4 (exit code 1), 5 (exit code 1), 6 (exit code 1), 7 (exit code 1), 8 (exit code 1)
E   Worker 1 raised bass_rust.PsumBankConflict: PSUM bank conflict (core 0): PE WRITE(banks) and the earlier DVE READ(banks) both use PSUM bank 3, partitions 0-31, and nothing orders them: the earlier instruction is DVE instruction #147 and engine PE is only synchronized with DVE instructions through #146. Two engines may not access one 2048-byte PSUM bank within the same 32-partition quadrant at the same time, reads included and whether or not their bytes overlap (here partitions 0-15 on DVE and 0-127 on PE): the bank is one single-ported RAM per partition and the hardware does not arbitrate. On trn2 the NEFF runs to completion and NRT reports TRAINIUM_NC_ERROR_TYPE_PSUM_COLLISION (NRT_EXEC_COMPLETED_WITH_ERR, code 1004), a colliding read can return corrupted data and a colliding Activation or DVE write is mostly dropped; measured for every pairing of a PE write, an Activation read or write and a DVE read or write in one block, clean across quadrants and across banks. Order the two with a semaphore wait, or put them on different banks. (neuron-cc's scheduler fences such pairs, in a 
E   Prior Instruction I-10641 : DVE TensorCopy wait:S[rwp]>=2 out=[dt.bfloat16@timed_kernel/rows_144_set+49152:[[768, 16], [1, 768]]] in=[dt.bfloat16@banks_set+3072:[[8192, 16], [1, 768]]]  update:S[rw]++1 layer=timed_kernel
E   Current Instruction I-9496 :  PE Matmult out=[dt.float32@banks_set+1536:[[4096, 128], [1, 256]]] in=[dt.bfloat16@timed_kernel/h2_216_set:[[2048, 128], [512, 4], [1, 64]], dt.bfloat16@timed_kernel/mwu_181_set+256:[[5632, 128], [1, 128]]] start_tensor_calc=True stop_tensor_calc=False tile_size=(128, 128) tile_position=(0, 0)  layer=timed_kernel
E   Prior READ AP: PhysicalAccessPattern(ap=[[8192, 16], [1, 768]], offset=3072, dtype=dt.bfloat16, dynamic_ap_info=None, memref='banks', memsetref='banks_set', shape_register=None, bass_ap=None)
E   Current WRITE AP: PhysicalAccessPattern(ap=[[4096, 128], [1, 256]], offset=1536, dtype=dt.float32, dynamic_ap_info=None, memref='banks', memsetref='banks_set', shape_register=None, bass_ap=None)
E   Prior Instruction Traceback:
E     File "test_sim_stack_gte_moonl_ernie.py", line 1161, in test_tile_stack_gte_moonl_ernie
E       _rtest()
E     File "test_sim_stack_gte_moonl_ernie.py", line 867, in test_tile_stack_gte_moonl_ernie
E       _ret = tile_stack_gte_moonl_ernie_kernel(tc, ins, outs)
E     File "src/main.py:6, in tile_stack_gte_moonl_ernie_kernel
E       schedule__run(tc, ins, outs)
E     File "src/schedule.py:194, in schedule__run
E       program(k)
E     File "src/schedule.py:167, in schedule__dve
E       gte_side__dve_rows(k)
E     File "src/gte/side.py:92, in gte_side__dve_rows
E       dve.tensor_copy(g.rows[64:80], gte_side__turned(k)).then_inc(s.rw, 1)
E   Current Instruction Traceback:
E     File "test_sim_stack_gte_moonl_ernie.py", line 1161, in test_tile_stack_gte_moonl_ernie
E       _rtest()
E     File "test_sim_stack_gte_moonl_ernie.py", line 867, in test_tile_stack_gte_moonl_ernie
E       _ret = tile_stack_gte_moonl_ernie_kernel(tc, ins, outs)
E     File "src/main.py:6, in tile_stack_gte_moonl_ernie_kernel
E       schedule__run(tc, ins, outs)
E     File "src/schedule.py:194, in schedule__run
E       program(k)
E     File "src/schedule.py:117, in schedule__pe
E       ernie_qkv__pe(k)
E     File "src/ernie/qkv.py:29, in ernie_qkv__pe
E       k.fill(3)
E     File "src/common/fill.py:14, in __call__
E       self.taken += next(self.steps, self) is not self
E     File "src/moonl/mlp.py:11, in moonl_mlp__steps
E       yield from common_mlp__up_steps(k, moonl_config__CFG, m.h2[:], m.mwg, m.mwu, g, moonl_mlp__G0)
E     File "src/common/mlp.py:19, in common_mlp__up_steps
E       last = pe.matmul(dst, w[:, t, first : first + 128], xp[:, :, t, :], start=t == 0, stop=t == cfg.KT - 1)
E   (The other workers' errors are in this exception's `raised`, and on stderr.)
1 failed
~~~

## Why

In the passing version side.turned lies in bank 3, and dve_rows copies it on DVE before e_qkv.dve_turn raises er to 1. PE waits for er 1 in src/ernie/qkv.py after 26+6+10+3=45 fill steps; step 49 is the first into bank 3. With k.fill(24) in src/moonl/first.py the sum is 49, and the run stopped on that matmul against the DVE copy. This isolates the fill count alone; the other reorderings were not tried.

The forecast for that try named RaceCondition; the message names PsumBankConflict, for the same pair.

In the original source (fa 2) and the passing version (er 1), PE's next write to turned's bank followed a wait on a count DVE raised after copying turned; with that write ahead of er 1, the run failed.

Read before the verdict: src/schedule.py:108-187, src/common/norms.py:1-62, src/common/attention.py:1-70, src/moonl/first.py:8-81, src/gte/side.py:79-95, src/ernie/keys.py:1-38, src/moonl/mlp.py:1-39, src/common/mlp.py:1-68, src/ernie/qkv.py:1-48, src/common/fill.py:1-20.
